# Will this change to a Trainium2 kernel pass its check?

The kernel runs 4 model parts in a row (aimv2, gmlpb, mamba370, rnnt) on the 8 cores of one Trainium2 chip. It is written with Tile and Bass and kept as a source tree under src/, which a build step joins into one file. The check builds it, runs it in the instruction-level simulator with the race detector on, and compares the outputs with a reference. The source before the change passes.

## The change

~~~diff
--- a/src/aimv2/attention.py
+++ b/src/aimv2/attention.py
@@ -105,7 +105,7 @@
         columns = vectors.turn(k, k.bank[1:3])
         lane, c = turned[2]
         lane.hold(nc.tensor, c)
-        warm(k, k.bank[3], 7)
+        warm(k, k.bank[3], 5)
         finished(k, "goff", *added[2:])
         finished(k, ["wsum", "wdiag", "prow"], (k.pe, counts[3]))
         finished(k, "wposT", *turned[2:])
--- a/src/aimv2/dense.py
+++ b/src/aimv2/dense.py
@@ -8,7 +8,7 @@
 from src.gmlpb.loads import constants
 from src.gmlpb.position import Turn, pad
 from src.mamba370 import weights
-ISSUE = {1: "down01", 2: "win1", 4: "win2", 5: "win0"}
+ISSUE = {1: "down01", 2: "win1", 4: "win2", 5: "down11"}
 def dense(k):
     nc = k.nc
     with section(k, "aimv2_dense"):
@@ -47,37 +47,33 @@
         k.act(nc.scalar.activation(k["hf"][:], k["spread"][:, vectors.A_LOG], ACT.Exp))
         copied[0].hold(nc.tensor, copied[1])
         k.dve.hold(nc.tensor, ready[-2])
-        pieces = [(k.bank[0], slice(0, 384)), (k.bank[4], slice(384, 512))]
+        pieces = [(k.bank[6], slice(0, 384)), (k.bank[4], slice(384, 512))]
         counts = [first_sums(k, 0, bank, cols=cols, late=(gate_up.GROUPS[-1][0], ready[-1])) for bank, cols in pieces]
-        sums = gate_up.later(k, 0, (k.bank[1], k.bank[2]))
-        ready = dense_in.norm_in(k, [(lambda i=i, p=p: first_out(k, 0, *p, counts[i]), p[1]) for i, p in enumerate(pieces)], k.bank[4])
-        k.stream.issue("down10")
-        nc.scalar.preload_act_table_set(GELU)
-        left = gate_up.later_out(k, 0, (k.bank[1], k.bank[2]), sums)
         k.io[0].hold(nc.tensor, rows)
         k.io[0].hold(nc.vector, rows)
-        done = dense_in.second_half(k, ready, [k.bank[b] for b in (0, 4, 1)], left)
+        seconds = [k.bank[b] for b in (5, 7, 0)]
+        dense_in.open_second(k, seconds)
+        ready = dense_in.norm_in(k, [(lambda i=i, p=p: first_out(k, 0, *p, counts[i]), p[1]) for i, p in enumerate(pieces)], k.bank[4])
+        nc.scalar.preload_act_table_set(GELU)
+        done = dense_in.second_half(k, ready, seconds)
         nc.scalar.preload_act_table_set(LN_EXP)
         c = dense_in.norm_second(k, done)
         ready = dense_in.rstd_second(k, c)
         send = dense_in.scale_second(k, ready)
         finished(k, "gvn", (k.dve, send))
         nc.scalar.preload_act_table_set(GELU)
-        banks = [k.bank[b] for b in (3, 6, 7)]
-        k.act.hold(nc.tensor, done[0])
+        banks = [k.bank[b] for b in (3, 1, 2)]
         counts = dense_in.first_half(k, banks)
-        k.pe.hold(nc.sync, counts[-1])
-        k.stream.issue("down11")
-        k.act.hold(nc.tensor, done[2])
-        turn.tiles(k.bank[0:2], 2)
-        sums = gate_up.later(k, 1, (k.bank[2], k.bank[4]))
-        dense_in.gelu_first(k, counts, banks)
-        gelued = k.act.n
+        k.act.hold(nc.tensor, done[1])
+        turn.tiles(seconds[0:2], 2)
+        sums = gate_up.later(k, 0, (k.bank[6], k.bank[4]))
+        gelued = list(dense_in.gelu_first(k, counts, banks))
         for _ in range(2):
             turned = turn.copy(nc.vector, k.dve)
-        end = gate_up.later_out(k, 1, (k.bank[2], k.bank[4]), sums)
+        end = gate_up.later_out(k, 0, (k.bank[6], k.bank[4]), sums)
         finished(k, "wposT", turned)
-        finished(k, ["bank0", "bank1"], turned)
-        finished(k, "bank2", (k.dve, end))
-        finished(k, "bank3", (k.act, gelued))
+        for b, c in zip((0, 3, 1, 2), [done[2], *gelued]):
+            finished(k, f"bank{b}", (k.act, c))
+        finished(k, ["bank4", "bank6"], (k.dve, end))
+        finished(k, ["bank5", "bank7"], turned)
 
--- a/src/aimv2/gate_up.py
+++ b/src/aimv2/gate_up.py
@@ -1,10 +1,10 @@
 from src.common.dims import ABC, ACT, ALU, D, OWN
 from src.common.lanes import Ring
 AHEAD = [(0, 3), (3, 3)]
-WHOLE = [(6, 2)]
-PART = [(8, 5), (13, 5), (18, 4)]
+WHOLE = [(6, 2), (8, 2), (10, 2)]
+PART = [(12, 5), (17, 5)]
 GROUPS = AHEAD + WHOLE + PART
-LATER = [(8, 4), (12, 5), (17, 5)]
+LATER = PART
 FIRST, LAST, ALL = (0, ABC), (ABC, D), (0, OWN)
 def _weight(k, which, f):
     if f < 20:
@@ -57,8 +57,8 @@
     sg_read = {}
     for g, (f0, cnt) in enumerate(GROUPS):
         pair = banks.take(nc.tensor)
-        tokens, width = (FIRST, OWN) if g < 2 else (ALL, OWN) if g < 3 else (FIRST, ABC)
-        read = _sums(k, pair, (f0, cnt), tokens, width, g < 3)
+        tokens, width = (FIRST, OWN) if g < 2 else (ALL, OWN) if g < 5 else (FIRST, ABC)
+        read = _sums(k, pair, (f0, cnt), tokens, width, g < 5)
         sg = k[f"sg{g % 2}"][:].rearrange("p i t -> p (i t)")[:, 0:width * cnt].rearrange("p (i t) -> p i t", t=width)
         view = [p[:, 0:width * cnt].rearrange("p (i t) -> p i t", t=width) for p in pair]
         k.pe.hold(nc.scalar, read[0])
--- a/src/aimv2/project.py
+++ b/src/aimv2/project.py
@@ -39,8 +39,9 @@
         view, c = flip(k, bank, k["h2_1"][:], 128, 4)
         k.pe.hold(nc.vector, c)
         gain = column(k, "aimv2_g_m", 8)
-        for t in range(8):
-            last = nc.vector.tensor_scalar(k["h2T"][:, t, ABC:ABC + D], view[:, t % 4, D * (t // 4):D * (t // 4) + D], gain[:, t:t + 1], None, ALU.mult)
+        for n in range(2):
+            tiles = slice(4 * n, 4 * n + 4)
+            last = nc.vector.tensor_tensor(k["h2T"][:, tiles, ABC:ABC + D], view[:, :, D * n:D * n + D], gain[:, tiles].unsqueeze(2).to_broadcast([128, 4, D]), ALU.mult)
         return k.dve, k.dve(last)
     def root(self):
         k, nc, dve, st = self.k, self.k.nc, self.k.dve, self.k["stats2"]
@@ -58,9 +59,11 @@
             k.dve.hold(nc.tensor, self.scaled[n])
             view, c = flip(k, banks[n], k["h2_0"][:, 512 * n:512 * n + 512], ABC, 4)
             k.pe.hold(engine, c)
-            for t in range(4):
-                to, g = k["h2T"][:, 4 * n + t, 0:ABC], gain[:, 4 * n + t:4 * n + t + 1]
-                last = engine.activation(to, view[:, t], ACT.Copy, scale=g) if engine is nc.scalar else engine.tensor_scalar(to, view[:, t], g, None, ALU.mult)
+            if engine is nc.vector:
+                last = engine.tensor_tensor(k["h2T"][:, 4:8, 0:ABC], view, gain[:, 4:8].unsqueeze(2).to_broadcast([128, 4, ABC]), ALU.mult)
+            else:
+                for t in range(4):
+                    last = engine.activation(k["h2T"][:, t, 0:ABC], view[:, t], ACT.Copy, scale=gain[:, t:t + 1])
             out.append((lane, lane(last)))
         return out
 
--- a/src/gmlpb/dense_in.py
+++ b/src/gmlpb/dense_in.py
@@ -19,20 +19,20 @@
     dve.hold(nc.tensor, c)
     view, c = flip(k, bank, xn[:], ABC, 4)
     return flip_out(k, k["ghT"][:], view, c, column(k, "gmlpb_g_a0", 8))
-def second_half(k, ready, banks, free):
+def open_second(k, banks):
+    for j in range(3):
+        k.nc.tensor.matmul(banks[j][0:ABC, :], k["ones"][32:33, 0:ABC], k["brow"][32:33, 512 * j:512 * j + 512], start=True, stop=False)
+def second_half(k, ready, banks):
     nc, pe, act = k.nc, k.pe, k.act
     done = []
     for j in range(3):
         ps = banks[j]
         (name, c0, n), = _weight(k, HALF + 512 * j, 512)
         k.stream.ready(nc.tensor, name)
-        if j == 2:
-            k.dve.hold(nc.tensor, free)
         for kt in range(4):
             k.dve.hold(nc.tensor, ready - 3 + kt)
-            nc.tensor.matmul(ps[0:ABC, :], k["ghT"][:, kt, :], k[name][:, kt, c0:c0 + n], start=kt == 0, stop=False)
-        c = pe(nc.tensor.matmul(ps[0:ABC, :], k["ones"][32:33, 0:ABC], k["brow"][32:33, 512 * j:512 * j + 512], start=False, stop=True))
-        pe.hold(nc.scalar, c)
+            last = nc.tensor.matmul(ps[0:ABC, :], k["ghT"][:, kt, :], k[name][:, kt, c0:c0 + n], start=False, stop=kt == 3)
+        pe.hold(nc.scalar, pe(last))
         done.append(act(nc.scalar.activation(k["gv"][:, 512 * j:512 * j + 512], ps[0:ABC, :], ACT.Gelu_apprx_tanh)))
     return done
 def norm_second(k, done):
@@ -65,5 +65,5 @@
         k.pe.hold(k.nc.scalar, counts[g])
         for i in range(cnt):
             last = k.nc.scalar.activation(k["uT"][:, u0 + i, :], banks[g][:, ABC * i:ABC * i + ABC], ACT.Gelu_apprx_tanh, bias=k["ucols"][:, u0 + i:u0 + i + 1])
-        k.act(last)
+        yield k.act(last)
 
--- a/src/gmlpb/dense_out.py
+++ b/src/gmlpb/dense_out.py
@@ -1,9 +1,10 @@
 from src.aimv2 import gate_up
-from src.aimv2.down import first_out, release, rest_out, rest_sums
+from src.aimv2.down import first_out, release
 from src.common.dims import ABC, ALU, LN_EXP
-from src.common.pe import Feed, warm
+from src.common.pe import warm
 from src.common.section import behind, finished, section
 from src.mamba370.own import norm_in, turned
+from src.rnnt import drive, loop
 def dense_out(k):
     nc, pe, dve = k.nc, k.pe, k.dve
     with section(k, "gmlpb_out"):
@@ -26,14 +27,14 @@
             for t in range(4 * g, 4 * g + 4):
                 mm = nc.tensor.matmul(k.bank[5][0:ABC, :], prod[:, t, :], k[f"wout{t // 6}"][:, t % 6, :], start=False, stop=t == 11)
         c = pe(mm)
-        multiplied = gate_up.later_mul(k, 2, k.bank[0:2])
+        multiplied = gate_up.later_mul(k, 1, (k.bank[0], k.bank[3]))
         finished(k, "hid", (dve, multiplied))
         for h in range(2):
             k.stream.release(f"wout{h}", pe, c)
         pe.hold(nc.vector, c)
         added = dve(nc.vector.tensor_tensor(y[:], k.bank[5][0:ABC, :], k["y0_0"][:, 0:512], ALU.add))
         finished(k, "y1", (dve, added))
-        k.first.take(8)
+        k.first.take(9)
         sent = norm_in(k, added, k.bank[6])
         finished(k, "send4", (dve, sent))
         dve.hold(nc.tensor, multiplied)
@@ -41,15 +42,13 @@
         finished(k, "y1T", (k.act, copied))
         k.first.drain()
         summed = pe.n
-        rest = Feed(rest_sums(k, k.bank[0], 0, 8))
-        rest.drain()
         first_out(k, 1, k.bank[7], count=summed)
-        summed = pe.n
+        state = loop.first(k, k.bank[3])
+        drive.bias_columns(k)
         release(k, 0)
         last = warm(k, k.bank[4], 1, 64)
         k.pool(nc.gpsimd.memset(k["pre"][:, :, 0:4], 0.0))
-        rest_out(k, k.bank[0], summed, "x1_1")
-        finished(k, ["bank0", "bank1", "bank5", "bank6", "bank7"], (pe, summed), (dve, dve.n), (k.act, copied))
+        finished(k, ["bank0", "bank1", "bank3", "bank5", "bank6", "bank7"], (pe, summed), (dve, dve.n), (k.act, copied))
         finished(k, "bank4", (pe, last))
         behind(k)
 
--- a/src/gmlpb/spatial.py
+++ b/src/gmlpb/spatial.py
@@ -5,6 +5,7 @@
 from src.common.section import behind, finished, section
 from src.gmlpb.config import parts
 from src.mamba370.weights import tap_diagonals
+BANKS = (0, 3, 1, 2)
 def spatial(k):
     nc, pe = k.nc, k.pe
     with section(k, "gmlpb_spatial"):
@@ -12,7 +13,7 @@
         copied, started = [], False
         for q in range(2):
             for th in range(2):
-                ps = k.bank[2 * q + th]
+                ps = k.bank[BANKS[2 * q + th]]
                 for c in range(8):
                     for rows, cols in parts(q):
                         mm = nc.tensor.matmul(ps[rows, 0:384], recv[:, c, cols], wposT[:, c, 384 * th:384 * th + 384], start=c == 0, stop=c == 7)
@@ -25,15 +26,16 @@
                 copied.append((k.dve, k.dve(nc.vector.scalar_tensor_tensor(k[f"send3_{q}"][:, 4 * th:4 * th + 4, :], out, k["ucols"][:, 12 + q:13 + q], off, ALU.mult, ALU.add))))
         for q in range(2):
             finished(k, f"send3_{q}", copied[2 * q + 1])
-        for b in range(2, 4):
-            finished(k, f"bank{b}", copied[b])
+        for i in range(2, 4):
+            finished(k, f"bank{BANKS[i]}", copied[i])
         behind(k)
         k.dve.hold(nc.vector)
         tap_diagonals(k)
         k.dve.hold(nc.tensor, copied[1][1])
-        sums = gate_up.later(k, 2, k.bank[0:2])
-        gate_up.later_tanh(k, 2, k.bank[0], sums[0])
+        pair = (k.bank[0], k.bank[3])
+        sums = gate_up.later(k, 1, pair)
+        gate_up.later_tanh(k, 1, pair[0], sums[0])
         k.first = Feed(first_pieces(k, 1, k.bank[7]))
-        k.first.take(4)
+        k.first.take(3)
         finished(k, "bank7", (pe, sums[1]))
 
--- a/src/mamba370/partial.py
+++ b/src/mamba370/partial.py
@@ -14,13 +14,12 @@
         for f in range(2):
             last = g.tensor_scalar(k["mwos"][:, f], k["mwos"][:, f], column(k, "own_g_o", 2)[:, f:f + 1], None, ALU.mult)
         self.s.mark("wo", k.pool, last)
-    def product(self, t):
+    def product(self, t, f):
         k, s, nc = self.k, self.s, self.k.nc
         number, reader = BANKS[t]
         s.need(nc.tensor, "wo", reader)
-        for f in range(2):
-            s.need(nc.tensor, f"F{f}")
-            last = nc.tensor.matmul(k.bank[number][:], k["mwos"][:, f, 128 * t:128 * t + 128], k[f"send5_{f}"][:].rearrange("p c l -> p (c l)"), start=f == 0, stop=f == 1)
+        s.need(nc.tensor, f"F{f}")
+        last = nc.tensor.matmul(k.bank[number][:], k["mwos"][:, f, 128 * t:128 * t + 128], k[f"send5_{f}"][:].rearrange("p c l -> p (c l)"), start=f == 0, stop=f == 1)
         s.mark(f"Y{t}", k.pe, last)
     def out(self, t, engine, lane):
         k, s = self.k, self.s
--- a/src/mamba370/sequence.py
+++ b/src/mamba370/sequence.py
@@ -1,6 +1,5 @@
 from src.common.dims import LN_EXP
 from src.common.lanes import Steps
-from src.common.pe import warm
 from src.common.section import behind, finished, section
 from src.mamba370 import link, steps
 from src.mamba370.mix import Mix
@@ -87,12 +86,12 @@
         mix.finish(0)
         nc.scalar.preload_act_table_set(LN_EXP)
         mix.join(3)
-        s.need(nc.tensor, "behind")
-        warm(k, bank[0], 4)
+        for t in range(4):
+            part.product(t, 0)
         mix.product(3)
         mix.finish(1)
         for t in range(4):
-            part.product(t)
+            part.product(t, 1)
             part.out(t, *(act if t % 2 else dve))
         for b, name in ((1, "Uz1"), (4, "F1"), (5, "X2"), (6, "X3")):
             finished(k, f"bank{b}", s.at[name])
--- a/src/rnnt/drive.py
+++ b/src/rnnt/drive.py
@@ -4,8 +4,7 @@
 GATES = (("r", 0, 4), ("n", 2, 5), ("z", 1, 6))
 def sums(k, bank):
     return k.bank[bank][:, 0:4 * A].rearrange("p (t a) -> p t a", t=4)
-def biases(k, ready):
-    k.dve.hold(k.nc.tensor, ready)
+def biases(k):
     for _, gate, bank in GATES:
         mm(k, sums(k, bank), k["ident"][:], k["rbias"][:, 4 * gate:4 * gate + 4].unsqueeze(2).to_broadcast([128, 4, A]), True)
 def bias_columns(k):
--- a/src/rnnt/last.py
+++ b/src/rnnt/last.py
@@ -5,14 +5,12 @@
 from src.mamba370 import own
 from src.rnnt import drive, loop, mlp
 LOADS = {0: "rup0", 2: "rup1", 4: "rdn0", 6: "rdn1"}
+REST = (2, 1, 1, 1, 1, 1, 1, 2, 0, 1)
 def last(k):
     nc = k.nc
     with section(k, "last"):
-        nc.scalar.preload_act_table_set(LN_EXP)
-        drive.bias_columns(k)
-        state = loop.first(k, k.bank[5])
-        drive.biases(k, state)
-        first_n = loop.early(k, state)
+        drive.biases(k)
+        first_n = loop.early(k)
         padded = k.pool(nc.gpsimd.memset(k["trC"][:], 0.0))
         gained = own.gained(k)
         product = Feed(own.w_out(k, gained, k.bank[2]))
@@ -23,7 +21,7 @@
         ready = own.add(k, scale, k.bank[2], k.pe.n, "y2T0")
         driven = drive.drive(k, ready)
         k.pool.hold(nc.vector, padded)
-        at, rest = {}, Feed(rest_sums(k, k.bank[0], 8, 22))
+        at, rest = {}, Feed(rest_sums(k, k.bank[0], 0, 22))
         def between(i):
             if i in LOADS:
                 k.pe.hold(nc.sync)
@@ -32,11 +30,10 @@
                 at["rows"] = own.rows(k, at.get("second", ready), k.bank[2], f"y2T{i // 4}")
             if i in (1, 2):
                 at["sums"] = own.add_up(k, i - 1, k.bank[3])
-            if i:
-                rest.take(1)
-            if i == 7:
+            rest.take(REST[i])
+            if i == 9:
                 at["rest"] = k.pe.n
-                release(k, 1, 2)
+                release(k, 0, 1, 2)
             if i == 8:
                 mlp.early(k, k.dve.n)
             if i == 9:
@@ -46,7 +43,7 @@
                 own.rows_out(k, at["rows"], k.bank[2], i // 4)
             if i == 2:
                 at["second"] = own.add(k, scale, k.bank[3], at["sums"], "y2T1")
-            if i == 7:
+            if i == 9:
                 rest_out(k, k.bank[0], at["rest"], "y0_1")
         end = loop.loop(k, driven, first_n, between, after)
         nc.scalar.preload_act_table_set(LN_EXP)
--- a/src/rnnt/loop.py
+++ b/src/rnnt/loop.py
@@ -21,8 +21,7 @@
     k.pe.hold(nc.vector, c)
     dve(nc.vector.tensor_copy(k["h0T"][:], view))
     return dve(nc.vector.tensor_copy(k["state0"][:], view))
-def early(k, ready):
-    k.dve.hold(k.nc.tensor, ready)
+def early(k):
     k.stream.ready(k.nc.tensor, "rback0", "rback1")
     return {bank: _back(k, bank, gate, k["h0T"], 0) for bank, gate in BACK}[N]
 def loop(k, driven, first_n, between, after):
--- a/src/rnnt/plan.py
+++ b/src/rnnt/plan.py
@@ -3,9 +3,9 @@
 from src.common.dims import BF16, F32, SEQ
 from src.rnnt.config import DIM
 PLAN = {
-    "rbias": (W + 44160, [128, 12], BF16),
-    "h0T": (W + 44192, [128, 4, SEQ], BF16),
-    **{n: (W + 44256 + 96 * i, [128, 4, SEQ], F32) for i, n in enumerate(("state0", "state1", "rg", "zg", "ng", "rn", "rn2", "gap", "part"))},
+    "rbias": (W + 46464, [128, 12], BF16),
+    "h0T": (W + 46496, [128, 4, SEQ], BF16),
+    **{n: (W + 46560 + 96 * i, [128, 4, SEQ], F32) for i, n in enumerate(("state0", "state1", "rg", "zg", "ng", "rn", "rn2", "gap", "part"))},
     "trC": (W + 53536, [128, 4, 64], BF16),
     "bmd": (CONST + 1664, [128, DIM], BF16),
     "x3": (W + 54048, [128, 4, 64], F32),
~~~

## Review

The diff drops the issue of down10 in src/aimv2/dense.py and puts down11 in ISSUE instead of win0. Where are the stream names issued, awaited and released over the whole of src/, and is win0 still issued anywhere?

~~~text
$ grep -rnE 'stream\.|ISSUE|win0|down10|down11|def (issue|release|ready)' src
src/aimv2/down.py:10:        k.stream.ready(nc.tensor, f"down{n}{f // 8}")
src/aimv2/down.py:28:            k.stream.ready(nc.tensor, f"down{n}{f // 8}")
src/aimv2/down.py:34:def release(k, *pieces):
src/aimv2/down.py:37:            k.stream.release(f"down{n}{j}", k.pe, k.pe.n)
src/aimv2/project.py:12:            k.stream.ready(nc.tensor, f"wo{h // 4}")
src/aimv2/project.py:28:                k.stream.release(f"wo{j}", k.pe, c)
src/aimv2/dense.py:11:ISSUE = {1: "down01", 2: "win1", 4: "win2", 5: "win0"}
src/aimv2/dense.py:16:        k.stream.issue("wout0")
src/aimv2/dense.py:23:        k.stream.issue("wpg")
src/aimv2/dense.py:32:        k.stream.take(nc.vector)
src/aimv2/dense.py:39:            if g in ISSUE:
src/aimv2/dense.py:40:                k.stream.issue(ISSUE[g])
src/aimv2/dense.py:54:        k.stream.issue("down10")
src/aimv2/dense.py:70:        k.stream.issue("down11")
src/aimv2/attention.py:43:        k.stream.issue("gate4")
src/aimv2/attention.py:96:        k.stream.issue("gu5")
src/aimv2/gate_up.py:20:            k.stream.ready(k.nc.tensor, name)
src/aimv2/gate_up.py:28:                k.stream.release(f"{m}{f // 4}", k.pe, k.pe.n)
src/aimv2/gate_up.py:30:                k.stream.release("gu5", k.pe, k.pe.n)
src/common/section.py:6:    k.stream.restart()
src/common/stream.py:25:    def issue(self, upto):
src/common/stream.py:34:    def ready(self, engine, *names):
src/common/stream.py:38:    def release(self, name, lane, count, last=True):
src/gmlpb/dense_in.py:28:        k.stream.ready(nc.tensor, name)
src/gmlpb/dense_in.py:53:            k.stream.ready(nc.tensor, *[name for name, *_ in pieces])
src/gmlpb/dense_in.py:61:        k.stream.release(f"win{j}", pe, pe.n)
src/gmlpb/dense_out.py:13:        k.stream.ready(nc.tensor, "wout0", "wout1")
src/gmlpb/dense_out.py:25:                k.stream.issue("down12")
src/gmlpb/dense_out.py:32:            k.stream.release(f"wout{h}", pe, c)
src/gmlpb/offset.py:6:    k.stream.ready(nc.scalar, name)
src/gmlpb/offset.py:18:        k.stream.release(f"wp{h}", k.pool, c)
src/gmlpb/position.py:8:        k.stream.ready(g, name)
src/gmlpb/position.py:14:            k.stream.release(name, k.pool, c)
src/gmlpb/spatial.py:22:                        k.stream.issue("wout1")
src/mamba370/partial.py:13:        k.stream.ready(g, "mwos")
src/mamba370/sequence.py:19:        k.stream.issue("rin1")
src/mamba370/sequence.py:71:        k.stream.release("wf", k.pe, k.pe.n)
src/mamba370/sequence.py:108:        k.stream.release("mwos", *s.at["Y3"])
src/mamba370/own.py:36:    k.stream.ready(k.nc.tensor, "mwo0", "mwo1")
src/mamba370/own.py:47:        k.stream.release(f"mwo{h}", k.pe, k.pe.n)
(50 lines in all)
~~~

The issue calls in the lines shown stand in dense.py lines 16-70, attention.py, dense_out.py 25, spatial.py 22 and sequence.py 19; win0 shows only in ISSUE at dense.py line 11, and issue takes an argument named upto at stream.py line 25. What do issue, ready, release and restart do with queue order and slots?

~~~text
$ cat -n src/common/stream.py | sed -n '1,70p'
1	from src.common.arena import RING, SLOT, SLOTS
2	from src.common.lanes import Lane
3	from src.common.section import finished
4	class Stream:
5	    def __init__(self, k, loads, slots):
6	        self.k, self.loads, self.next = k, loads, 0
7	        self.lane = [Lane(k.tc, f"slot{s}") for s in range(SLOTS + 1)]
8	        self.slot = {load[0]: s for load, s in zip(loads, slots, strict=True)}
9	        self.holder, self.freed = {}, set()
10	        self.credit, self.arrival = {}, {}
11	        k.lanes += self.lane
12	        k.loose |= set(self.lane)
13	    def restart(self):
14	        self.credit, self.arrival = {}, {}
15	    def take(self, engine):
16	        name, shape, _ = self.loads[self.next]
17	        s = self.slot[name]
18	        old = self.holder.get(s)
19	        assert old is None or old in self.freed, f"{name} would overwrite {old}, which is still in use"
20	        for lane, count in self.credit.pop(s, ()):
21	            lane.hold(engine, count)
22	        self.holder[s] = name
23	        self.next += 1
24	        return self.k.place(name, RING + SLOT * s, shape)
25	    def issue(self, upto):
26	        k = self.k
27	        while upto not in self.holder.values() or self.holder[self.slot[upto]] != upto:
28	            name, _, parts = self.loads[self.next]
29	            t, lane = self.take(k.nc.sync), self.lane[self.slot[name]]
30	            for where, src in parts(k):
31	                lane.dma(k.nc.sync.dma_start(out=t[where], in_=src))
32	            self.arrival[name] = lane.n
33	            finished(k, name, (lane, lane.n))
34	    def ready(self, engine, *names):
35	        for name in names:
36	            if name in self.arrival:
37	                self.lane[self.slot[name]].hold(engine, self.arrival[name])
38	    def release(self, name, lane, count, last=True):
39	        s = self.slot[name]
40	        arrived = [(self.lane[s], self.arrival[name])] if name in self.arrival else []
41	        finished(self.k, name, *arrived, (lane, count))
42	        if last:
43	            self.credit[s] = ((lane, count),)
44	            self.freed.add(name)
~~~

Stream.issue loads every item in list order up to the name, and take at lines 18-19 asserts that the old holder of the slot was freed. The order list and slot of each name bear on whether down11 trips that. src/common/stream.py line 8 pairs loads with slots, so where are they set; does src/schedule.py hold them?

~~~text
$ cat -n src/schedule.py | sed -n '1,75p'
1	from src.aimv2 import loads as aimv2_loads
2	from src.aimv2.attention import attention
3	from src.aimv2.dense import dense
4	from src.common import exchange, outputs
5	from src.common.dims import ABC
6	from src.gmlpb import loads as gmlpb_loads
7	from src.gmlpb.dense_out import dense_out
8	from src.gmlpb.spatial import spatial
9	from src.mamba370 import loads as mamba_loads
10	from src.mamba370.sequence import sequence
11	from src.rnnt.last import last
12	from src.rnnt import loads as rnnt_loads
13	LOADS = [*gmlpb_loads.POSITION, *aimv2_loads.FIRST, mamba_loads.W_IN[0], gmlpb_loads.W_OUT[0], *mamba_loads.W_IN[1:], *aimv2_loads.DOWN[0],
14	         *gmlpb_loads.W_IN, *aimv2_loads.DOWN[1][:2], gmlpb_loads.W_OUT[1], aimv2_loads.DOWN[1][2], mamba_loads.W_OUT[2], *mamba_loads.W_OUT[:2], *rnnt_loads.GATES[2:],
15	         *rnnt_loads.GATES[:2], *rnnt_loads.DENSE]
16	SLOT = [*range(14), 1,
17	        0, 14, 2, 3,
18	        4, 5, 6,
19	        7, 0, 2,
20	        8, 9,
21	        10, 11,
22	        0, 13, 12,
23	        2, 7, 1, 14,
24	        10, 3, 4, 8, 0]
25	def run(k):
26	    attention(k)
27	    turn = "R e S t -> S e R t"
28	    exchange.send(k, (k["recv1a"][:], k["send1a"][:], turn), (k["recv1b"][:], k["send1b"][:], turn))
29	    dense(k)
30	    exchange.send(k, (k["recv2"][0:ABC], k["gvn"][:].rearrange("p (s f) -> p s f", s=8), "R t S f -> S t R f"))
31	    spatial(k)
32	    exchange.send(k, *[(k[f"recv3_{q}"][:], k[f"send3_{q}"][:], "R f S t -> S f R t") for q in range(2)])
33	    dense_out(k)
34	    exchange.send(k, (k["recv4"][:], k["send4"][:], "R p q l -> S p R q l"))
35	    arrived = k.nc.gpsimd.tensor_copy(k["ghalf"][0:1, 0:1], k["recv4"][0:1, 0, 0, 0:1])
36	    early = outputs.gather_early(k, arrived)
37	    sequence(k)
38	    exchange.send(k, *[(k[f"recv5_{f}"][:], k[f"send5_{f}"][:], "R p S l -> S p R l") for f in range(2)])
39	    arrived = k.nc.gpsimd.tensor_copy(k["ghalf"][0:1, 1:2], k["recv5_1"][0:1, 0, 0:1])
40	    with k.tc.issue_after(arrived.ins):
41	        exchange.send(k, *[(k[f"recvb_{i}"][:], k[f"sendb_{i}"][:], "R p S q l -> S p R q l") for i in range(2)])
42	    outputs.store_early(k, *early)
43	    last(k)
44	    outputs.late(k, arrived)
~~~

src/schedule.py lines 13-24 list POSITION, FIRST, weights and slots 0-13 and 1, but the names in those lists were not shown, so the earlier holders of the slots of down10 and down11 stay open. What releases does gate_up.py make per group, and with what PART, at the old line numbers?

~~~text
$ cat -n src/aimv2/gate_up.py | sed -n '1,80p'
1	from src.common.dims import ABC, ACT, ALU, D, OWN
2	from src.common.lanes import Ring
3	AHEAD = [(0, 3), (3, 3)]
4	WHOLE = [(6, 2)]
5	PART = [(8, 5), (13, 5), (18, 4)]
6	GROUPS = AHEAD + WHOLE + PART
7	LATER = [(8, 4), (12, 5), (17, 5)]
8	FIRST, LAST, ALL = (0, ABC), (ABC, D), (0, OWN)
9	def _weight(k, which, f):
10	    if f < 20:
11	        name = f"{('gate', 'up')[which]}{f // 4}"
12	        return name, k[name][:, :, 128 * (f % 4):128 * (f % 4) + 128]
13	    return "gu5", k["gu5"][:, which, :, 128 * (f - 20):128 * (f - 20) + 128]
14	def _sums(k, pair, tiles, tokens, width, free=True):
15	    (f0, cnt), (t0, n) = tiles, tokens
16	    for f in range(f0, f0 + cnt):
17	        counts = []
18	        for which in range(2):
19	            name, w = _weight(k, which, f)
20	            k.stream.ready(k.nc.tensor, name)
21	            at = width * (f - f0) + (t0 if width == OWN else 0)
22	            for kt in range(8):
23	                last = k.nc.tensor.matmul(pair[which][:, at:at + n], w[:, kt, :], k["h2T"][:, kt, t0:t0 + n], start=kt == 0, stop=kt == 7)
24	            if f == f0 + cnt - 1 or f % 4 == 3:
25	                counts.append(k.pe(last))
26	        if free and (f % 4 == 3 or f == 21):
27	            for m in ("gate", "up") if f < 20 else ():
28	                k.stream.release(f"{m}{f // 4}", k.pe, k.pe.n)
29	            if f == 21:
30	                k.stream.release("gu5", k.pe, k.pe.n)
31	    return counts
32	def ahead(k, g, pair):
33	    _sums(k, pair, AHEAD[g], LAST, OWN, False)
34	def later(k, g, pair):
35	    return _sums(k, pair, LATER[g], LAST, D)
36	def _tokens(g, bank):
37	    return bank[:, 0:D * LATER[g][1]].rearrange("p (i t) -> p i t", t=D)
38	def later_tanh(k, g, bank, count):
39	    k.pe.hold(k.nc.scalar, count)
40	    k.dve.hold(k.nc.scalar)
41	    return k.act(k.nc.scalar.activation(k["dth"][:, 0:LATER[g][1]], _tokens(g, bank), ACT.Tanh, scale=0.5))
42	def later_mul(k, g, pair, count=0):
43	    nc, (f0, cnt) = k.nc, LATER[g]
44	    part = k["dpart"][:, 0:cnt]
45	    k.dve(nc.vector.scalar_tensor_tensor(part, k["dth"][:, 0:cnt], 1.0, _tokens(g, pair[0]), ALU.add, ALU.mult))
46	    k.pe.hold(nc.vector, count)
47	    k.dve.hold(nc.vector)
48	    return k.dve(nc.vector.scalar_tensor_tensor(k["hid"][:, f0:f0 + cnt, ABC:OWN], part, 0.5, _tokens(g, pair[1]), ALU.mult, ALU.mult))
49	def later_out(k, g, pair, counts):
50	    k.act.hold(k.nc.vector, later_tanh(k, g, pair[0], counts[0]))
51	    return later_mul(k, g, pair, counts[1])
52	def gate_up(k, ready, behind):
53	    nc, act, dve, hid = k.nc, k.act, k.dve, k["hid"]
54	    banks = Ring([(k.bank[2 * i], k.bank[2 * i + 1]) for i in range(2)])
55	    for lane, c in ready:
56	        lane.hold(nc.tensor, c)
57	    sg_read = {}
58	    for g, (f0, cnt) in enumerate(GROUPS):
59	        pair = banks.take(nc.tensor)
60	        tokens, width = (FIRST, OWN) if g < 2 else (ALL, OWN) if g < 3 else (FIRST, ABC)
61	        read = _sums(k, pair, (f0, cnt), tokens, width, g < 3)
62	        sg = k[f"sg{g % 2}"][:].rearrange("p i t -> p (i t)")[:, 0:width * cnt].rearrange("p (i t) -> p i t", t=width)
63	        view = [p[:, 0:width * cnt].rearrange("p (i t) -> p i t", t=width) for p in pair]
64	        k.pe.hold(nc.scalar, read[0])
65	        if g >= 2:
66	            dve.hold(nc.scalar, sg_read[g - 2])
67	        c = act(nc.scalar.activation(sg, view[0], ACT.Silu))
68	        act.hold(nc.vector, c)
69	        k.pe.hold(nc.vector, read[1])
70	        sg_read[g] = dve(nc.vector.tensor_tensor(hid[:, f0:f0 + cnt, 0:width], sg, view[1], ALU.mult))
71	        banks.give((act, c), (dve, sg_read[g]))
72	        behind(g)
73	    return [sg_read[g] for g in range(len(GROUPS))]
~~~

Together with gate_up.py, the order of calls in dense decides when down11 is loaded. At which group g does dense.py issue each name?

~~~text
$ cat -n src/aimv2/dense.py | sed -n '11,84p'
11	ISSUE = {1: "down01", 2: "win1", 4: "win2", 5: "win0"}
12	def dense(k):
13	    nc = k.nc
14	    with section(k, "aimv2_dense"):
15	        own, turn = Own(k), Turn(k)
16	        k.stream.issue("wout0")
17	        rows = constants(k, k.io[0])
18	        own.last_sums()
19	        own.sums(0)
20	        own.last_root()
21	        c = own.sums(1)
22	        k.pe.hold(nc.sync, c)
23	        k.stream.issue("wpg")
24	        ready = [own.last_turn(k.bank[6])]
25	        own.root()
26	        turn.tiles(k.bank[4:6], 0)
27	        for lane, c in ready:
28	            lane.hold(nc.tensor, c)
29	        gate_up.ahead(k, 0, (k.bank[0], k.bank[1]))
30	        ready += own.turn((k.bank[7], k.bank[6]))
31	        gate_up.ahead(k, 1, (k.bank[2], k.bank[3]))
32	        k.stream.take(nc.vector)
33	        nc.scalar.preload_act_table_set(SILU)
34	        for _ in range(2):
35	            copied = turn.copy(nc.scalar, k.act)
36	        def behind(g):
37	            if g == 0:
38	                pad(k, nc.vector, k.dve, "wposT")
39	            if g in ISSUE:
40	                k.stream.issue(ISSUE[g])
41	            if g == 1:
42	                weights.halves(k)
43	            if 2 <= g <= 4:
44	                weights.fold(k, g - 2)
45	        ready = gate_up.gate_up(k, ready, behind)
46	        nc.scalar.preload_act_table_set(LN_EXP)
47	        k.act(nc.scalar.activation(k["hf"][:], k["spread"][:, vectors.A_LOG], ACT.Exp))
48	        copied[0].hold(nc.tensor, copied[1])
49	        k.dve.hold(nc.tensor, ready[-2])
50	        pieces = [(k.bank[0], slice(0, 384)), (k.bank[4], slice(384, 512))]
51	        counts = [first_sums(k, 0, bank, cols=cols, late=(gate_up.GROUPS[-1][0], ready[-1])) for bank, cols in pieces]
52	        sums = gate_up.later(k, 0, (k.bank[1], k.bank[2]))
53	        ready = dense_in.norm_in(k, [(lambda i=i, p=p: first_out(k, 0, *p, counts[i]), p[1]) for i, p in enumerate(pieces)], k.bank[4])
54	        k.stream.issue("down10")
55	        nc.scalar.preload_act_table_set(GELU)
56	        left = gate_up.later_out(k, 0, (k.bank[1], k.bank[2]), sums)
57	        k.io[0].hold(nc.tensor, rows)
58	        k.io[0].hold(nc.vector, rows)
59	        done = dense_in.second_half(k, ready, [k.bank[b] for b in (0, 4, 1)], left)
60	        nc.scalar.preload_act_table_set(LN_EXP)
61	        c = dense_in.norm_second(k, done)
62	        ready = dense_in.rstd_second(k, c)
63	        send = dense_in.scale_second(k, ready)
64	        finished(k, "gvn", (k.dve, send))
65	        nc.scalar.preload_act_table_set(GELU)
66	        banks = [k.bank[b] for b in (3, 6, 7)]
67	        k.act.hold(nc.tensor, done[0])
68	        counts = dense_in.first_half(k, banks)
69	        k.pe.hold(nc.sync, counts[-1])
70	        k.stream.issue("down11")
71	        k.act.hold(nc.tensor, done[2])
72	        turn.tiles(k.bank[0:2], 2)
73	        sums = gate_up.later(k, 1, (k.bank[2], k.bank[4]))
74	        dense_in.gelu_first(k, counts, banks)
75	        gelued = k.act.n
76	        for _ in range(2):
77	            turned = turn.copy(nc.vector, k.dve)
78	        end = gate_up.later_out(k, 1, (k.bank[2], k.bank[4]), sums)
79	        finished(k, "wposT", turned)
80	        finished(k, ["bank0", "bank1"], turned)
81	        finished(k, "bank2", (k.dve, end))
82	        finished(k, "bank3", (k.act, gelued))
~~~

The names inside FIRST, POSITION, W_IN and DOWN of src/schedule.py lines 13-15 are still to be seen. Which load names with which tuples do the loads files define, in what order?

~~~text
$ grep -rnE '^(FIRST|POSITION|W_IN|W_OUT|DOWN|GATES|DENSE)|^ +[\[\(\*]+.*(gate|up|down|wp|win|wo|gu5|\{)|^ +\(f?"' src
src/aimv2/plan.py:17:    **{f"xn{i}": (W + 36864 + 2048 * i, [128, DIM], BF16) for i in range(XN)},
src/aimv2/plan.py:18:    **{f"xt{i}": (W + 45056 + 2048 * i, [128, DIM], BF16) for i in range(TILES)},
src/aimv2/plan.py:19:    **{f"pT{i}": (W + 38912 + 1024 * i, [128, 512], BF16) for i in range(PT)},
src/aimv2/loads.py:10:FIRST = [(f"wo{j}", [128, 4, 1024], _cols("aimv2_w_o", 0, 1024, 512 * j, 512 * j + 512)) for j in range(2)]
src/aimv2/loads.py:13:FIRST += [("gu5", [128, 2, 8, 256], _two(2560, 256))]
src/aimv2/loads.py:14:DOWN = [[(f"down{n}{j}", [128, 8, 512], _down(n, j, cnt)) for j, cnt in enumerate((8, 8, 6))] for n in range(2)]
src/aimv2/gate_up.py:8:FIRST, LAST, ALL = (0, ABC), (ABC, D), (0, OWN)
src/common/vectors.py:5:FIRST = {"gmlpb_g_a0": 0, "gmlpb_b_a0": 4, "mamba370_g_a": 8, "mamba370_g_o": 16, "taps": 32, "rnnt_g_m": 48, "rnnt_b_m": 52, "rnnt_b_mup": 56,
src/gmlpb/plan.py:7:    **{f"wpp{i}": (WPP[i], [ABC, CORES, ABC], BF16) for i in range(8)},
src/gmlpb/loads.py:23:POSITION = [(f"wp{h}", [ABC, 4, T], _w_pos(h)) for h in range(2)]
src/gmlpb/loads.py:24:W_IN = [(f"win{j}", [128, 4, 1024], _w_in(j)) for j in (1, 2, 0)]
src/gmlpb/loads.py:25:W_OUT = [(f"wout{h}", [128, 6, DIM], _w_out(h)) for h in range(2)]
src/mamba370/plan.py:17:    **{n: (CONST + 2688 + 64 * i, [128, 4, 4], F32) for i, n in enumerate(("xb", "ab", "da", "runp"))},
src/mamba370/loads.py:13:W_IN = [("wzv", [128, 2, 8, 256], _zv), ("wpg", [128, 8, 260], _pg), ("wf", [128, 4, 772], None)]
src/mamba370/loads.py:14:W_OUT = [*[(f"mwo{h}", [128, 8, 512], _out(h)) for h in range(2)], ("mwos", [128, 2, 512], _own)]
src/rnnt/drive.py:4:GATES = (("r", 0, 4), ("n", 2, 5), ("z", 1, 6))
src/rnnt/plan.py:8:    **{n: (W + 44256 + 96 * i, [128, 4, SEQ], F32) for i, n in enumerate(("state0", "state1", "rg", "zg", "ng", "rn", "rn2", "gap", "part"))},
src/rnnt/loads.py:6:GATES = [(f"rin{h}", [128, 2, 3, 512], _gates("rnnt_w_in", h)) for h in range(2)]
src/rnnt/loads.py:7:GATES += [(f"rback{h}", [128, 2, 3, 512], _gates("rnnt_w_back", h)) for h in range(2)]
src/rnnt/loads.py:8:DENSE = [("rwo", [128, 4, 512], _plain("rnnt_w_o", 0, 512, 0, 512))]
src/rnnt/loads.py:9:DENSE += [(f"rup{h}", [128, 4, 1024], _plain("rnnt_w_mup", 1024 * h, 1024, 0, 512)) for h in range(2)]
src/rnnt/loads.py:10:DENSE += [(f"rdn{h}", [128, 8, 512], _plain("rnnt_w_mdown", 0, 512, 1024 * h, 1024 * h + 1024)) for h in range(2)]
~~~

gate2 and up2 (slots 8, 9 if gate and up alternate, likely) free at f 11, group 4, before group 5 issues down11. Open: rest_sums now reads tiles 0 to 8 in last.py after dense_out.py still calls release(k, 0), unchanged in the diff. Which weights and pieces does release free, and which do rest_sums and first_pieces read, in src/aimv2/down.py?

~~~text
$ cat -n src/aimv2/down.py | sed -n '1,75p'
1	from src.common.dims import ABC, ALU, D
2	from src.common.pe import Feed
3	from src.common.section import finished
4	TILES = 22
5	def first_pieces(k, n, bank, lo=0, hi=TILES, cols=slice(0, 512), late=(TILES, 0)):
6	    nc = k.nc
7	    for f in range(lo, hi):
8	        if f == late[0]:
9	            k.dve.hold(nc.tensor, late[1])
10	        k.stream.ready(nc.tensor, f"down{n}{f // 8}")
11	        last = nc.tensor.matmul(bank[0:ABC, cols], k["hid"][:, f, 0:ABC], k[f"down{n}{f // 8}"][:, f % 8, cols], start=f == lo, stop=f == hi - 1)
12	        if f == hi - 1:
13	            k.pe(last)
14	        yield
15	def first_sums(k, *args, **kwargs):
16	    Feed(first_pieces(k, *args, **kwargs)).drain()
17	    return k.pe.n
18	def first_out(k, n, bank, cols=slice(0, 512), count=None):
19	    k.pe.hold(k.nc.vector, count)
20	    place = slice(512 * n + cols.start, 512 * n + cols.stop)
21	    c = k.dve(k.nc.vector.tensor_tensor(k["y0_0"][:, place], bank[0:ABC, cols], k["x1_0"][:, place], ALU.add))
22	    finished(k, "y0_0", (k.dve, c))
23	    return c
24	def rest_sums(k, bank, lo, hi):
25	    nc = k.nc
26	    for f in range(lo, hi):
27	        for n in range(2):
28	            k.stream.ready(nc.tensor, f"down{n}{f // 8}")
29	            last = nc.tensor.matmul(bank[D * n:D * n + D, :], k["hid"][:, f, ABC:ABC + D], k[f"down{n}{f // 8}"][:, f % 8, :], start=f == lo, stop=f == hi - 1)
30	        if f == hi - 1:
31	            k.pe(last)
32	        if f % 2:
33	            yield
34	def release(k, *pieces):
35	    for j in pieces:
36	        for n in range(2):
37	            k.stream.release(f"down{n}{j}", k.pe, k.pe.n)
38	def rest_out(k, bank, count, name):
39	    k.pe.hold(k.nc.vector, count)
40	    finished(k, name, (k.dve, k.dve(k.nc.vector.tensor_tensor(k[name][:], bank[:], k["x1_1"][:], ALU.add))))
~~~

src/aimv2/down.py lines 34-37 free down00 and down10 on release(k, 0), while lines 24-33 with lo 0 read both for f 0 to 7, two f a yield. Schedule slots 4 and 8 go to rup1 and rdn0. In src/rnnt/last.py, does the issue at i 2 and 4 come before or after rest.take, and what holds the sync queue?

~~~text
$ cat -n src/rnnt/last.py | sed -n '1,72p'
1	from src.aimv2.down import release, rest_out, rest_sums
2	from src.common.dims import LN_EXP, SIGMOID
3	from src.common.pe import Feed, warm
4	from src.common.section import behind, finished, section
5	from src.mamba370 import own
6	from src.rnnt import drive, loop, mlp
7	LOADS = {0: "rup0", 2: "rup1", 4: "rdn0", 6: "rdn1"}
8	def last(k):
9	    nc = k.nc
10	    with section(k, "last"):
11	        nc.scalar.preload_act_table_set(LN_EXP)
12	        drive.bias_columns(k)
13	        state = loop.first(k, k.bank[5])
14	        drive.biases(k, state)
15	        first_n = loop.early(k, state)
16	        padded = k.pool(nc.gpsimd.memset(k["trC"][:], 0.0))
17	        gained = own.gained(k)
18	        product = Feed(own.w_out(k, gained, k.bank[2]))
19	        product.take()
20	        scale = own.scale(k, gained, k.bank[3])
21	        product.drain()
22	        nc.scalar.preload_act_table_set(SIGMOID)
23	        ready = own.add(k, scale, k.bank[2], k.pe.n, "y2T0")
24	        driven = drive.drive(k, ready)
25	        k.pool.hold(nc.vector, padded)
26	        at, rest = {}, Feed(rest_sums(k, k.bank[0], 8, 22))
27	        def between(i):
28	            if i in LOADS:
29	                k.pe.hold(nc.sync)
30	                k.stream.issue(LOADS[i])
31	            if i in (0, 4):
32	                at["rows"] = own.rows(k, at.get("second", ready), k.bank[2], f"y2T{i // 4}")
33	            if i in (1, 2):
34	                at["sums"] = own.add_up(k, i - 1, k.bank[3])
35	            if i:
36	                rest.take(1)
37	            if i == 7:
38	                at["rest"] = k.pe.n
39	                release(k, 1, 2)
40	            if i == 8:
41	                mlp.early(k, k.dve.n)
42	            if i == 9:
43	                warm(k, k.bank[2], 2)
44	        def after(i):
45	            if i in (0, 4):
46	                own.rows_out(k, at["rows"], k.bank[2], i // 4)
47	            if i == 2:
48	                at["second"] = own.add(k, scale, k.bank[3], at["sums"], "y2T1")
49	            if i == 7:
50	                rest_out(k, k.bank[0], at["rest"], "y0_1")
51	        end = loop.loop(k, driven, first_n, between, after)
52	        nc.scalar.preload_act_table_set(LN_EXP)
53	        end = mlp.mlp(k, end)
54	        finished(k, "y3", (k.dve, end))
55	        behind(k)
~~~

The effect of release rests also on finished: it is called at stream.py line 41 for the released name. Does src/common/section.py close the tile at once, or at the end of a section?

~~~text
$ cat -n src/common/section.py | sed -n '1,60p'
1	from contextlib import contextmanager
2	@contextmanager
3	def section(k, name):
4	    for lane in k.lanes:
5	        lane.restart()
6	    k.stream.restart()
7	    k.used, k.early, done = {}, {}, {}
8	    with k.tc.tile_critical(name=name, done=done):
9	        yield
10	        ends = [(lane, lane.n) for lane in k.lanes if lane.n and lane not in k.loose]
11	        for tensor_name, tensor in k.used.items():
12	            for lane, count in k.early.get(tensor_name, ends):
13	                done.setdefault((lane.sem, count), []).append(tensor[:])
14	        for lane in k.lanes:
15	            if lane.n:
16	                done.setdefault((lane.sem, lane.n), [])
17	    k.used = None
18	def finished(k, names, *at):
19	    last = {}
20	    for lane, count in at:
21	        last[lane] = max(count, last.get(lane, 0))
22	    at = tuple(last.items())
23	    for n in [names] if isinstance(names, str) else names:
24	        k.early[n] = at
25	def behind(k):
26	    t = k["scrap"]
27	    k.dve(k.nc.vector.memset(t[0:1, 0:1], 0.0))
28	    k.act(k.nc.scalar.copy(t[32:33, 0:1], k["eps"][32:33, :]))
29	    if k.pool.n:
30	        k.pool.hold(k.nc.gpsimd)
31	        k.pool(k.nc.gpsimd.memset(t[64:65, 0:1], 0.0))
~~~

last.py lines 28-36 issue the load before rest.take: at i 2 rup1 goes to slot 4 of down00 after f 0 to 5 if one take is one yield. section.py ties each used tensor to the lane counts given to finished, or else to the counts at the end of the section. How does Feed.take step, and where is k.place defined?

~~~text
$ grep -rnE 'class Feed|def (take|drain|place|__getitem__|between|hold)|between\(|after\(|next\(|self\.(used|tiles|live|at)\b|\.release\(|tc\.(tile|place|alloc)' src
src/aimv2/down.py:37:            k.stream.release(f"down{n}{j}", k.pe, k.pe.n)
src/aimv2/norm.py:39:    def drain(self, i):
src/aimv2/project.py:28:                k.stream.release(f"wo{j}", k.pe, c)
src/aimv2/scores.py:7:    def take(self, name, reader):
src/aimv2/attend.py:66:    def place(self, b):
src/aimv2/qkv.py:43:    return f"E{w}{next(c for c, (c0, n) in CHUNKS.items() if c0 <= 128 * tile < c0 + n)}"
src/aimv2/gate_up.py:28:                k.stream.release(f"{m}{f // 4}", k.pe, k.pe.n)
src/aimv2/gate_up.py:30:                k.stream.release("gu5", k.pe, k.pe.n)
src/schedule.py:40:    with k.tc.issue_after(arrived.ins):
src/common/section.py:8:    with k.tc.tile_critical(name=name, done=done):
src/common/kit.py:7:    def __getitem__(self, b):
src/common/kit.py:20:        self.kept, self.used = {}, None
src/common/kit.py:26:    def place(self, name, offset, shape, dtype=BF16):
src/common/kit.py:28:        if self.used is not None:
src/common/kit.py:29:            self.used[name] = t
src/common/kit.py:31:    def __getitem__(self, name):
src/common/kit.py:34:        if self.used is not None:
src/common/kit.py:35:            self.used[name] = self.kept[name]
src/common/outputs.py:26:    with k.tc.issue_after(after.ins):
src/common/outputs.py:30:    with k.tc.issue_after(k.nc.sync.dma_start(out=mark[:, :], in_=k["recv5_1"][0:1, 0, 0:16]).ins):
src/common/outputs.py:34:    with k.tc.issue_after(after.ins):
src/common/arena.py:18:    def place(self, name, offset, shape, dtype=BF16):
src/common/stream.py:15:    def take(self, engine):
src/common/lanes.py:3:        self.sem, self.n, self.seen = tc.alloc_semaphore(name), 0, {}
src/common/lanes.py:12:    def hold(self, engine, count=None):
src/common/lanes.py:21:    def take(self, *engines):
src/common/lanes.py:32:        self.k, self.at, self.reader = k, {}, {}
src/common/lanes.py:35:            lane, count = self.at[name]
src/common/lanes.py:38:        self.at[name] = (lane, lane(inst))
src/common/lanes.py:39:    def take(self, engine, buffer, reader):
src/common/pe.py:18:class Feed:
src/common/pe.py:23:    def take(self, n=1):
src/common/pe.py:27:                    next(self.queue[0])
src/common/pe.py:34:    def drain(self):
src/gmlpb/dense_in.py:61:        k.stream.release(f"win{j}", pe, pe.n)
src/gmlpb/dense_out.py:32:            k.stream.release(f"wout{h}", pe, c)
src/gmlpb/offset.py:18:        k.stream.release(f"wp{h}", k.pool, c)
src/gmlpb/position.py:14:            k.stream.release(name, k.pool, c)
src/mamba370/sequence.py:71:        k.stream.release("wf", k.pe, k.pe.n)
src/mamba370/sequence.py:108:        k.stream.release("mwos", *s.at["Y3"])
(50 lines in all)
~~~

The grep shows Feed.take stepping queue[0] by next at pe.py 23-27, and place in kit.py 26 and arena.py 18. At i 2, rup1 would be placed over down00 before f 6 and 7 read it. What does src/common/arena.py do with an older tensor whose bytes are placed again?

~~~text
$ cat -n src/common/arena.py | sed -n '1,60p'
1	from concourse import mybir
2	from src.common.dims import BF16, F32
3	KB = 1024
4	TOTAL = 206 * KB
5	CONST = 0
6	RECV = 6 * KB
7	WORK = 22 * KB
8	RING = 86 * KB
9	SLOT = 8 * KB
10	SLOTS = 14
11	EXTRA = RING + SLOT * SLOTS
12	class Arena:
13	    def __init__(self, nc):
14	        self.nc = nc
15	        self.slab = nc.alloc_sbuf_tensor("arena", [128, TOTAL], mybir.dt.uint8)
16	        self.base = 16512
17	        self.bank = [nc.alloc_psum_tensor(f"bank{b}", [128, 512], F32) for b in range(8)]
18	    def place(self, name, offset, shape, dtype=BF16):
19	        return self.nc.alloc_sbuf_tensor_at(name, list(shape), dtype, offset=self.base + offset)
~~~

Beside the arena, the step count of a take decides whether f 6 and 7 of down00 are still unread at i 2. Does Feed.take in src/common/pe.py lines 18-40 advance one yield per unit, so that REST 2, 1 gives f 0 to 5 before the third take?

~~~text
$ cat -n src/common/pe.py | sed -n '1,45p'
1	from src.common.dims import ALU, BF16
2	def mm(k, out, lhsT, rhs, start, stop=False):
3	    return k.nc.tensor.matmul(out, lhsT, rhs, start=start, stop=stop, skip_group_check=True)
4	def flip(k, bank, src, n, tiles, width=128):
5	    step = 1024 // tiles
6	    ps = bank[:].bitcast(BF16).rearrange("p (t n) -> p t n", n=step)
7	    for t in range(tiles):
8	        last = k.nc.tensor.transpose(ps[0:width, t, 0:n], src[:, width * t:width * t + width], k["ident"][0:n, 0:n])
9	    return ps[0:width, :, 0:n], k.pe(last)
10	def flip_out(k, out, view, count, cols=None):
11	    k.pe.hold(k.nc.vector, count)
12	    if cols is None:
13	        return k.dve(k.nc.vector.tensor_copy(out, view))
14	    tiles = view.shape[1]
15	    for t in range(tiles):
16	        c = k.dve(k.nc.vector.tensor_scalar(out[:, t, :], view[:, t, :], cols[:, t:t + 1], cols[:, tiles + t:tiles + t + 1], ALU.mult, ALU.add))
17	    return c
18	class Feed:
19	    def __init__(self, *pieces):
20	        self.queue = list(pieces)
21	    def add(self, *pieces):
22	        self.queue += pieces
23	    def take(self, n=1):
24	        for i in range(n):
25	            while self.queue:
26	                try:
27	                    next(self.queue[0])
28	                    break
29	                except StopIteration:
30	                    self.queue.pop(0)
31	            else:
32	                return i
33	        return n
34	    def drain(self):
35	        while self.take():
36	            pass
37	def warm(k, bank, n, columns=512):
38	    for _ in range(n):
39	        last = k.nc.tensor.matmul(bank[:, 0:columns], k["ones"][:], k["ones"][:, 0:1].to_broadcast([128, columns]), start=True, stop=True)
40	    return k.pe(last)
~~~

Feed.take does one next per unit (pe.py 23-33), so takes of 2, 1, 1 read f 0-3, 4-5, 6-7. Arena.place (arena.py 18-19) only allocates at base plus the given offset. At i 2 the rup1 load into slot 4 precedes the reads of down00 f 6 and 7. Open, unread: banks 5, 7, 0 opened early, banks 0 and 3, the moved rnnt tiles. Does the check report this overlap?

## Verdict

1. The change moves rest_sums for f 0 to 7 from dense_out.py to last.py, where it shares Feed(rest_sums(k, k.bank[0], 0, 22)), but dense_out.py keeps release(k, 0).
2. Before, down00 and down10 were read in full before that release, and last.py started at f 8.
3. schedule.py 13-24 give down00 slot 4 and down10 slot 8; rup1 and rdn0 take those slots again. down00 is already in freed, so the assertion at stream.py 19 is silent, and restart cleared the credit.
4. REST begins 2, 1, 1. A yield follows each odd f (down.py 32-33), so f 0-3 are read at i 0, f 4-5 at i 1 and f 6-7 at i 2.
5. In between(2), last.py 28-30 hold sync on PE counts so far and issue rup1 before the rest.take of i 2. The DMA writes slot 4 while the matmuls of f 6 and 7 read down00; neither waits for the other. This weighs most and likely fires.
6. rdn0 at i 4 comes after f 7, with a PE hold, so slot 8 is closed.
7. dense.py: down11 at group 5 needs slots 8 and 9. Group 4 frees gate2 and up2 at f 11, likely the holders; the order inside FIRST was not read.
8. Open: the early bias matmuls in banks 5, 7, 0, bank 3 in dense_out, and the new rnnt offsets. They weigh less.

Forecast: data race.

## The check

~~~text
tile_stack_aimv2_gmlpb_mamba370_rnnt.py: 52 modules, 2240 lines
E   concourse.bass_interp.WorkerRaceCondition: Worker process crashed during simulation: 1 (exit code 1), 2 (exit code 1), 3 (exit code 1), 4 (exit code 1), 5 (exit code 1), 6 (exit code 1), 7 (exit code 1), 8 (exit code 1)
E   Worker 1 raised bass_rust.RaceCondition: Single-core race (core 0)
E   READ(timed_kernel/down00_1662) without proper synchronization with prior op WRITE(timed_kernel/rup1_4300) that updates slot4 to 48, but this READ only waited on slot4 >= 32. The prior op is SDMA packets on HWDGE queue of SP (qSPDynamicHW) engines 0,1,2,3,4,5,6,7,8,9,10,11,12,13,14,15 (#85 on engine 0).
E   Prior Instruction I-4301 :  SP DMACopy wait:S[slot4]>=32 out=[dt.bfloat16@timed_kernel/rup1_4300_set:[[4096, 128], [1024, 4], [1, 256]]] in=[dt.bfloat16@rnnt_w_mup_set+1024:[[2048, 128], [262144, 4], [1, 256]]] queue=qSPDynamicHW mode=Copy oob_is_err=True cce_op=AluOpType.bypass single_packet=False ant_dge_precooked=True  update:S[slot4]+=16 layer=timed_kernel
E   Current Instruction I-4313 :  PE Matmult out=[dt.float32@bank0_set:[[512, 64], [1, 512]]] in=[dt.bfloat16@timed_kernel/down00_1662_set+3072:[[4096, 128], [1, 512]], dt.bfloat16@timed_kernel/hid_1549_set+1056:[[3520, 128], [1, 64]]] start_tensor_calc=False stop_tensor_calc=False tile_size=(128, 64) tile_position=(0, 0)  layer=timed_kernel
E   Prior WRITE AP: PhysicalAccessPattern(ap=[[4096, 128], [1024, 4], [1, 256]], offset=0, dtype=dt.bfloat16, dynamic_ap_info=None, memref='timed_kernel/rup1_4300', memsetref='timed_kernel/rup1_4300_set', shape_register=None, bass_ap=None)
E   Current READ AP: PhysicalAccessPattern(ap=[[4096, 128], [1, 512]], offset=3072, dtype=dt.bfloat16, dynamic_ap_info=None, memref='timed_kernel/down00_1662', memsetref='timed_kernel/down00_1662_set', shape_register=None, bass_ap=None)
E   Shadow view of prior WRITE:2476
E   Shadow view of current READ:2482
E   Prior Instruction Traceback:
E     File "test_sim_stack_aimv2_gmlpb_mamba370_rnnt.py", line 1161, in test_tile_stack_aimv2_gmlpb_mamba370_rnnt
E       _rtest()
E     File "test_sim_stack_aimv2_gmlpb_mamba370_rnnt.py", line 867, in test_tile_stack_aimv2_gmlpb_mamba370_rnnt
E       _ret = tile_stack_aimv2_gmlpb_mamba370_rnnt_kernel(tc, ins, outs)
E     File "src/main.py:26, in tile_stack_aimv2_gmlpb_mamba370_rnnt_kernel
E       schedule__run(k)
E     File "src/schedule.py:43, in schedule__run
E       rnnt_last__last(k)
E     File "src/rnnt/last.py:48, in rnnt_last__last
E       end = rnnt_loop__loop(k, driven, first_n, between, after)
E     File "src/rnnt/loop.py:56, in rnnt_loop__loop
E       between(i)
E     File "src/rnnt/last.py:28, in between
E       k.stream.issue(rnnt_last__LOADS[i])
E     File "src/common/stream.py:31, in issue
E       lane.dma(k.nc.sync.dma_start(out=t[where], in_=src))
E   Current Instruction Traceback:
E     File "test_sim_stack_aimv2_gmlpb_mamba370_rnnt.py", line 1161, in test_tile_stack_aimv2_gmlpb_mamba370_rnnt
E       _rtest()
E     File "test_sim_stack_aimv2_gmlpb_mamba370_rnnt.py", line 867, in test_tile_stack_aimv2_gmlpb_mamba370_rnnt
E       _ret = tile_stack_aimv2_gmlpb_mamba370_rnnt_kernel(tc, ins, outs)
E     File "src/main.py:26, in tile_stack_aimv2_gmlpb_mamba370_rnnt_kernel
E       schedule__run(k)
E     File "src/schedule.py:43, in schedule__run
E       rnnt_last__last(k)
E     File "src/rnnt/last.py:48, in rnnt_last__last
E       end = rnnt_loop__loop(k, driven, first_n, between, after)
E     File "src/rnnt/loop.py:56, in rnnt_loop__loop
E       between(i)
E     File "src/rnnt/last.py:33, in between
...
E     File "src/aimv2/down.py:29, in aimv2_down__rest_sums
E       last = nc.tensor.matmul(bank[common_dims__D * n:common_dims__D * n + common_dims__D, :], k["hid"][:, f, common_dims__ABC:common_dims__ABC + common_dims__D], k[f"down{n}{f // 8}"][:, f % 8, :], start=f == lo, stop=f == hi - 1)
E   caused by RuntimeError: in instruction I-4313: OpDebugInfo(OpDebugInfoData { op_name: None, tensorizer_id: None, filename: Some("tile_stack_aimv2_gmlpb_mamba370_rnnt.py"), lineno: Some(980), bass_funcname: Some("aimv2_down__rest_sums"), kernel_name: Some("test_tile_stack_aimv2_gmlpb_mamba370_rnnt:timed_kernel"), 
E   (The other workers' errors are in this exception's `raised`, and on stderr.)
1 failed
~~~

## Finding the cause

The race detector names the write of rup1 and the read of down00 at element 3072, which is f 6 times 512. Moving one yield from i 7 to i 1 would put f 6 and 7 ahead of the rup1 load, if a counted matmul follows them. What does loop.py count after between(i)?

~~~text
$ cat -n src/rnnt/loop.py | sed -n '1,75p'
1	from src.common.dims import ACT, ALU, SEQ, STEPS
2	from src.common.pe import flip, mm
3	from src.rnnt import drive
4	R, N, Z, DRIVE_N = 4, 1, 6, 5
5	BACK = ((R, 0), (N, 2), (Z, 1))
6	def _sums(k, bank, i):
7	    if bank == N:
8	        return k.bank[N][:, 0:4 * SEQ].rearrange("p (t b) -> p t b", t=4)
9	    return _slot(drive.sums(k, bank), i)
10	def _slot(t, i):
11	    return t[:, :, SEQ * i:SEQ * i + SEQ]
12	def _back(k, bank, gate, state, i):
13	    out = _sums(k, bank, i)
14	    for t in range(4):
15	        for kt in range(4):
16	            last = mm(k, out[:, t], k[f"rback{kt // 2}"][:, kt % 2, gate, 128 * t:128 * t + 128], state[:, kt, :], bank == N and t == kt == 0, kt == 3)
17	    return k.pe(last)
18	def first(k, bank):
19	    nc, dve = k.nc, k.dve
20	    view, c = flip(k, bank, k["h0"][:], SEQ, 4)
21	    k.pe.hold(nc.vector, c)
22	    dve(nc.vector.tensor_copy(k["h0T"][:], view))
23	    return dve(nc.vector.tensor_copy(k["state0"][:], view))
24	def early(k):
25	    k.stream.ready(k.nc.tensor, "rback0", "rback1")
26	    return {bank: _back(k, bank, gate, k["h0T"], 0) for bank, gate in BACK}[N]
27	def loop(k, driven, first_n, between, after):
28	    nc, pe, act, dve = k.nc, k.pe, k.act, k.dve
29	    rg, zg, ng, rn, rn2, gap, part = (k[n] for n in ("rg", "zg", "ng", "rn", "rn2", "gap", "part"))
30	    done, moved = {R: driven["r"], N: max(first_n, driven["n"]), Z: driven["z"]}, 0
31	    for i in range(STEPS):
32	        old, new = k[f"state{i % 2}"], k[f"state{1 - i % 2}"]
33	        if i:
34	            dve.hold(nc.tensor, moved)
35	            done = {bank: _back(k, bank, gate, _slot(k["trC"], i - 1), i) for bank, gate in BACK}
36	        pe.hold(nc.scalar, done[R])
37	        c = act(nc.scalar.activation(rg[:], _sums(k, R, i), ACT.Sigmoid))
38	        act.hold(nc.vector, c)
39	        pe.hold(nc.vector, done[N])
40	        dve(nc.vector.tensor_tensor(rn[:], rg[:], _sums(k, N, i), ALU.mult))
41	        dve.hold(nc.vector)
42	        c = dve(nc.vector.tensor_tensor(rn2[:], rn[:], _sums(k, DRIVE_N, i), ALU.add))
43	        dve.hold(nc.scalar, c)
44	        c = act(nc.scalar.activation(ng[:], rn2[:], ACT.Tanh))
45	        pe.hold(nc.scalar, done[Z])
46	        read = act(nc.scalar.activation(zg[:], _sums(k, Z, i), ACT.Sigmoid))
47	        act.hold(nc.vector, c)
48	        dve(nc.vector.tensor_tensor(gap[:], old[:], ng[:], ALU.subtract))
49	        act.hold(nc.vector, read)
50	        dve.hold(nc.vector)
51	        dve(nc.vector.tensor_tensor(part[:], zg[:], gap[:], ALU.mult))
52	        dve.hold(nc.vector)
53	        moved = dve(nc.vector.tensor_tensor(_slot(k["trC"], i), ng[:], part[:], ALU.add))
54	        if i + 1 < STEPS:
55	            dve(nc.vector.tensor_tensor(new[:], ng[:], part[:], ALU.add))
56	        between(i)
57	        after(i)
58	    for h in range(2):
59	        k.stream.release(f"rback{h}", pe, pe.n)
60	    return moved
~~~

The sync hold before the rup1 load takes its default count. Which count does Lane.hold in src/common/lanes.py use when none is given, and can an uncounted matmul fall outside it?

~~~text
$ cat -n src/common/lanes.py | sed -n '1,45p'
1	class Lane:
2	    def __init__(self, tc, name):
3	        self.sem, self.n, self.seen = tc.alloc_semaphore(name), 0, {}
4	    def restart(self):
5	        self.n, self.seen = 0, {}
6	    def __call__(self, inst, by=1):
7	        inst.then_inc(self.sem, by)
8	        self.n += by
9	        return self.n
10	    def dma(self, inst):
11	        return self(inst, 16)
12	    def hold(self, engine, count=None):
13	        count = self.n if count is None else count
14	        if count > self.seen.get(engine.engine, 0):
15	            engine.wait_ge(self.sem, count)
16	            self.seen[engine.engine] = count
17	class Ring:
18	    def __init__(self, items):
19	        self.items, self.turn = list(items), -1
20	        self.credit = [None] * len(self.items)
21	    def take(self, *engines):
22	        self.turn += 1
23	        credit = self.credit[self.turn % len(self.items)]
24	        for lane, count in credit or ():
25	            for engine in engines:
26	                lane.hold(engine, count)
27	        return self.items[self.turn % len(self.items)]
28	    def give(self, *credit):
29	        self.credit[self.turn % len(self.items)] = credit
30	class Steps:
31	    def __init__(self, k):
32	        self.k, self.at, self.reader = k, {}, {}
33	    def need(self, engine, *names):
34	        for name in names:
35	            lane, count = self.at[name]
36	            lane.hold(engine, count)
37	    def mark(self, name, lane, inst):
38	        self.at[name] = (lane, lane(inst))
39	    def take(self, engine, buffer, reader):
40	        if buffer in self.reader:
41	            self.need(engine, self.reader[buffer])
42	        self.reader[buffer] = reader
~~~

loop.py lines 33-35 count the three _back sums at i 2 before between(2), and Lane.hold takes the full count when none is given, so reads queued at i 1 lie inside the sync hold. Does the check pass once f 6 and 7 are taken at i 1?

The message names a PE read of down00 at element 3072, which is f 6 of 512 columns, after the DMA that writes rup1; the read waited on slot4 up to 32 and the write brings it to 48. Both tensors lie in slot 4. The change starts rest_sums at f 0 in last.py and sets REST to 2, 1, 1, and so on. Each yield covers two f, so i 0 reads f 0-3 and i 1 reads f 4-5. In between(2) the sync queue waits for the PE count so far, issues rup1, and only then rest.take queues f 6 and 7 on PE, so that hold does not cover them. stream.take saw down00 as freed by release(k, 0) in dense_out.py, so its assertion stayed silent. The REST line of the change sets off the race.

~~~diff
--- a/src/rnnt/last.py
+++ b/src/rnnt/last.py
@@ -5,7 +5,7 @@
 from src.mamba370 import own
 from src.rnnt import drive, loop, mlp
 LOADS = {0: "rup0", 2: "rup1", 4: "rdn0", 6: "rdn1"}
-REST = (2, 1, 1, 1, 1, 1, 1, 2, 0, 1)
+REST = (2, 2, 1, 1, 1, 1, 1, 1, 0, 1)
 def last(k):
     nc = k.nc
     with section(k, "last"):
~~~

The race on slot 4 should go away: f 0 to 7 are queued by i 1, and the counted _back sums of i 2 follow them before the sync hold. The sum of REST stays 11, so the last yield still falls at i 9. The check likely passes; the banks and offsets not read remain a lesser risk.

~~~text
tile_stack_aimv2_gmlpb_mamba370_rnnt.py: 52 modules, 2240 lines
Relative error of output 0 in the simulator: 3.594e-03
Relative error of output 1 in the simulator: 5.473e-03
Relative error of output 2 in the simulator: 7.301e-03
Relative error of output 3 in the simulator: 8.547e-03
1 passed
~~~

## Why

The change made src/rnnt/last.py run rest_sums from f 0 with REST starting 2, 1, 1, so rest_sums had not yet queued f 6 and 7 at i 2. There between(2) holds the sync queue on the PE count so far, issues rup1 into slot 4, where down00 lies, and only then queues those reads, which the hold does not cover. The race detector named this pair: a read of down00 at element 3072, which is f 6, against the rup1 write that brings slot4 to 48. With one unit of REST moved from i 7 to i 1, the check passed. In these runs the kernel raced when reads of down00 were queued after the rup1 load into its slot, and passed when they were all queued earlier and the PE count held before that load covered them.

Read before the verdict: src/common/stream.py:1-70, src/schedule.py:1-75, src/aimv2/gate_up.py:1-80, src/aimv2/dense.py:11-84, src/aimv2/down.py:1-75, src/rnnt/last.py:1-72, src/common/section.py:1-60, src/common/arena.py:1-60, src/common/pe.py:1-45.
